# Will this change to a Trainium2 kernel pass its check?

The kernel runs 3 model parts in a row (dinov, qwen, clip) on the 8 cores of one Trainium2 chip. It is written with Tile and Bass and kept as a source tree under src/, which a build step joins into one file. The check builds it, runs it in the instruction-level simulator with the race detector on, and compares the outputs with a reference. The source before the change passes.

## The change

~~~diff
--- a/src/clip/stages.py
+++ b/src/clip/stages.py
@@ -67,8 +67,10 @@
 def clip_input(program):
     segment = program.arena.segment("clip.x_in")
     rows = [segment.tile(bf16(P, DIM), name=f"rows_{ch.name}") for ch in CHUNKS]
+    cores = lambda die: [GROUP * die + r for r in range(GROUP)]
+    block = lambda ch, j: rows[ch.index][BLK * j : BLK * (j + 1), :]
     wanted = [
-        (ch.row0 + BLK * (2 * j + die), rows[ch.index][BLK * j : BLK * (j + 1), :], [GROUP * die + r for r in range(GROUP)])
+        (ch.row0 + BLK * (2 * j + die), block(ch, j), cores(die))
         for ch in CHUNKS for j in range(ch.n // BLK) for die in range(DIES)
     ]
     return HandOver(program.exchange, wanted, rows)
--- a/src/common/arena.py
+++ b/src/common/arena.py
@@ -1,5 +1,6 @@
 from src.common.banks import BankSet, HeldBanks
 from src.common.basics import BANK_BYTES, BF16, F32, I32, PSUM_BANKS
+from src.common.memory import BANKS, BUFS, check, SEGMENTS
 ALIGN = 32
 _SIZES = {BF16: 2, F32: 4, I32: 4}
 class Kind:
@@ -18,7 +19,7 @@
     def __init__(self, start, each, bufs):
         self.start, self.each, self.bufs, self.turn = start, each, bufs, 0
 class Segment:
-    def __init__(self, arena, name, *ranges, bufs=1):
+    def __init__(self, arena, name, ranges, bufs):
         self.arena, self.name, self.ranges, self.bufs = arena, name, ranges, bufs
         self._next = [start for start, _ in ranges]
         self._slots = {}
@@ -41,23 +42,23 @@
         slot.turn += 1
         return self.arena.sbuf.tile(kind.shape, kind.dtype, name=name, offset=at)
 class Arena:
-    def __init__(self, tc, stack, segments, banks):
+    def __init__(self, tc, stack):
         self.tc = tc
         room = (tc.nc.sbuf_top - tc.nc.sbuf_base) // ALIGN * ALIGN
-        for name, (ranges, _) in segments.items():
+        for name, ranges in SEGMENTS.items():
             for start, end in ranges:
-                assert 0 <= start < end <= room and start % ALIGN == end % ALIGN == 0, f"{name}: {start} to {end} of {room}"
-        self._plan, self._banks = segments, banks
+                aligned = start % ALIGN == end % ALIGN == 0
+                assert aligned and 0 <= start < end <= room, f"{name}: {start} to {end} of {room}"
+        check()
         self.sbuf = stack.enter_context(tc.sbuf_pool(name="sbuf", bufs=1))
         self.psum = stack.enter_context(tc.psum_pool(name="psum", bufs=1))
         self.segments = {}
     def segment(self, name):
         if name not in self.segments:
-            ranges, bufs = self._plan[name]
-            self.segments[name] = Segment(self, name, *ranges, bufs=bufs)
+            self.segments[name] = Segment(self, name, SEGMENTS[name], BUFS.get(name, 1))
         return self.segments[name]
     def banks(self, name, held=False):
-        return (HeldBanks if held else BankSet)(self, self._banks[name])
+        return (HeldBanks if held else BankSet)(self, BANKS[name])
     def bank(self, bank, kind, name):
         n = -(-kind.width // BANK_BYTES)
         assert 0 <= bank and bank + n <= PSUM_BANKS, name
--- a/src/common/layer.py
+++ b/src/common/layer.py
@@ -2,7 +2,6 @@
 from src.common.constants import Constants, Vectors
 from src.common.counting import Counters
 from src.common.exchange import Exchange
-from src.common.memory import BANKS, check, SEGMENTS
 from src.common.stream import Stream
 class Layer:
     name = None
@@ -25,9 +24,8 @@
         return self.stream.next(count, after=self.last_matmul, **how)
 class Program:
     def __init__(self, tc, stack):
-        check()
         self.tc = tc
-        self.arena = Arena(tc, stack, SEGMENTS, BANKS)
+        self.arena = Arena(tc, stack)
         self.exchange = Exchange(tc)
         self.stream = Stream(tc)
         self.counters = Counters(tc)
--- a/src/common/memory.py
+++ b/src/common/memory.py
@@ -1,46 +1,58 @@
-def stack(at, end, /, **sizes):
-    out = {}
-    for name, size in sizes.items():
-        out[name] = ((at, at + size),)
-        at += size
-    assert at <= end, f"{at - end} bytes too many"
-    return out
-def segments(layer, bufs=(), **ranges):
-    bufs = dict(bufs)
-    return {f"{layer}.{name}": (tuple(r), bufs.get(name, 1)) for name, r in ranges.items()}
+from src.common import layer
 TOP = 212832
-SEGMENTS = (
-    {"constants": (((0, 1536),), 1)}
-    | segments("dinov", **stack(1536, 15488, const=13952))
-    | segments("dinov", w_raw=[(15488, 24704)], w_raw_v=[(27776, 32384)], w_hidden=[(15488, 64640), (110208, 159360)])
-    | segments("dinov", w_o=[(TOP - 36864, TOP)], w_down=[(TOP - 36864, TOP), (15488, 27776)])
-    | segments("dinov", (("ln1_chunk", 2),), **stack(64640, TOP - 36864, att=75104, x_in=22656, ln1=6912, ln1_chunk=6464))
-    | segments("dinov", **stack(139744, TOP - 36864, exps=33952))
-    | segments("dinov", (("gate", 3),), late=[(64640, 96896)], **stack(159360, 168288, ln2=5472, gate=3456))
-    | segments("dinov", (("final", 3),), rows=[(53888, 60032)], final=[(103040, 103904)])
-    | segments(
-        "qwen", (("work", 2), ("small", 2)),
-        landing=[(1536, 9216), (158752, 166432), (205152, TOP)],
-        w_down=[(169504, 175648), (9216, 27648), (166432, 169504)],
-        w_first=[(27776, 52352)],
-        **stack(52352, 158752, send=7680, hid=5760, pt=4800, state=21024, small=2176, work=10240, w_att=43008, const=5952, work1=5760),
-        early_send=[(52352, 53888)],
-        **stack(60032, 70592, early_hid=5760, early_pt=4800),
-        start=[(166432, 169504)],
-        junk=[(9216, 12288)],
-        x_in=[(169504, 175648)],
-        w_second=[(175968, 205152)],
-    )
-    | segments(
-        "clip", (("temp", 2),),
-        keep=[(1536, 27776), (143456, 175968), (201568, TOP), (98816, 104032)],
-        w_up=[(27776, 53376)],
-        temp=[(53376, 65792), (68864, 98816), (65792, 68864)],
-        **stack(104032, 143456, x_in=7680, w_att=28160, loads=3584),
-        w_down=[(175968, 201568)],
-        start=[(175968, 183648)],
-    )
-)
+_PROGRAM = {"constants": [(0, 1536)]}
+_DINOV = {
+    "const": [(1536, 15488)],
+    "w_raw": [(15488, 24704)],
+    "w_raw_v": [(27776, 32384)],
+    "w_hidden": [(15488, 64640), (110208, 159360)],
+    "w_o": [(175968, TOP)],
+    "w_down": [(175968, TOP), (15488, 27776)],
+    "att": [(64640, 139744)],
+    "x_in": [(139744, 162400)],
+    "ln1": [(162400, 169312)],
+    "ln1_chunk": [(169312, 175776)],
+    "exps": [(139744, 173696)],
+    "late": [(64640, 96896)],
+    "ln2": [(159360, 164832)],
+    "gate": [(164832, 168288)],
+    "final": [(103040, 103904)],
+    "rows": [(53888, 60032)],
+}
+_QWEN = {
+    "x_in": [(169504, 175648)],
+    "const": [(147040, 152992)],
+    "w_att": [(104032, 147040)],
+    "w_first": [(27776, 52352)],
+    "w_second": [(175968, 205152)],
+    "w_down": [(169504, 175648), (9216, 27648), (166432, 169504)],
+    "landing": [(1536, 9216), (158752, 166432), (205152, TOP)],
+    "state": [(70592, 91616)],
+    "small": [(91616, 93792)],
+    "work": [(93792, 104032)],
+    "work1": [(152992, 158752)],
+    "send": [(52352, 60032)],
+    "hid": [(60032, 65792)],
+    "pt": [(65792, 70592)],
+    "start": [(166432, 169504)],
+    "junk": [(9216, 12288)],
+    "early_send": [(52352, 53888)],
+    "early_hid": [(60032, 65792)],
+    "early_pt": [(65792, 70592)],
+}
+_CLIP = {
+    "x_in": [(104032, 111712)],
+    "w_att": [(111712, 139872)],
+    "loads": [(139872, 143456)],
+    "w_up": [(27776, 53376)],
+    "w_down": [(175968, 201568)],
+    "start": [(175968, 183648)],
+    "keep": [(1536, 27776), (143456, 175968), (201568, TOP), (98816, 104032)],
+    "temp": [(53376, 65792), (68864, 98816), (65792, 68864)],
+}
+_LAYERS = {"dinov": _DINOV, "qwen": _QWEN, "clip": _CLIP}
+SEGMENTS = _PROGRAM | {f"{layer}.{name}": r for layer, table in _LAYERS.items() for name, r in table.items()}
+BUFS = {"dinov.ln1_chunk": 2, "dinov.gate": 3, "dinov.final": 3, "qwen.work": 2, "qwen.small": 2, "clip.temp": 2}
 BANKS = {
     "dinov.ln1": {"turned0": 0, "turned1": 1, "q01": (2, 3), "k01": (4, 5), "qk2": (6, 7)},
     "dinov.att": {"score0": 0, "score1": 2, "acc": 4, "side": 7},
@@ -49,7 +61,7 @@
     "qwen.held": {"mlp": range(4), "pairs": (4, 5), "others": (6, 7)},
     "clip.all": {"mm": range(3), "s": (3, 4), "t": (5, 6), "warm": 7},
 }
-_QWEN = "send hid pt state small work const work1 landing w_second"
+_MLP = "qwen: send hid pt state small work const work1 landing w_first w_second"
 PHASES = {
     "dinov, LN1": "dinov: const w_raw w_raw_v att x_in ln1 ln1_chunk w_o",
     "dinov, attention": "dinov: const w_hidden.0 att exps w_o",
@@ -57,19 +69,19 @@
     "dinov, down": "dinov: const late w_down rows final qwen: early_send const w_att start x_in",
     "qwen, first attention": "qwen: early_send early_hid early_pt state small work w_att const work1 start junk x_in "
     "landing w_first dinov: rows",
-    "qwen, MLPs": f"qwen: {_QWEN} w_att w_first w_down",
-    "qwen, last MLP": f"qwen: {_QWEN} w_first w_down clip: x_in w_att loads",
+    "qwen, MLPs": f"{_MLP} w_att w_down",
+    "qwen, last MLP": f"{_MLP} clip: x_in w_att loads",
     "clip": "clip: keep w_up temp x_in w_att loads w_down",
 }
 def check():
     for phase, names in PHASES.items():
-        taken, layer = [(*SEGMENTS["constants"][0][0], "constants")], None
+        taken, layer = [(*SEGMENTS["constants"][0], "constants")], None
         for name in names.split():
             if name.endswith(":"):
                 layer = name[:-1]
                 continue
             name, _, first = name.partition(".")
-            ranges = SEGMENTS[f"{layer}.{name}"][0]
+            ranges = SEGMENTS[f"{layer}.{name}"]
             taken += [(start, end, f"{layer}.{name}") for start, end in (ranges[:1] if first else ranges)]
         taken.sort()
         for (_, end, one), (start, _, other) in zip(taken, taken[1:]):
--- a/src/dinov/guard.py
+++ b/src/dinov/guard.py
@@ -113,9 +113,8 @@
             exact_tile(k, at, q, keys, pool)
         for h in range(H):
             unsafe = pool.tile(f32(P, 1), name="x_unsafe")
-            nc.vector.tensor_scalar(
-                out=unsafe[:], in0=k.safe[:, 3 - h // 2 : 4 - h // 2], scalar1=-1.0, scalar2=1.0, op0=ALU.mult, op1=ALU.add
-            )
+            safe = k.safe[:, 3 - h // 2 : 4 - h // 2]
+            nc.vector.tensor_scalar(out=unsafe[:], in0=safe, scalar1=-1.0, scalar2=1.0, op0=ALU.mult, op1=ALU.add)
             part = k.mix_exact[:, h * NT : (h + 1) * NT, :]
             nc.vector.tensor_scalar_mul(part, part, unsafe[:])
 
--- a/src/dinov/plan.py
+++ b/src/dinov/plan.py
@@ -65,12 +65,12 @@
 WO_UNITS = (4, 6, 8, 10, 12, 14, 16, 23, 26, 27, 28, 29)
 TURN_A = (3, 4)
 V2_LATE = (5, 6, 7, 8)
+V_FIRST = 3
+WARM = 9
 OUT_CHUNKS = ((0, 2, 0), (0, 2, 1), (2, 2, 0), (2, 2, 1), (4, 1, 0), (4, 1, 1), (5, 1, 0), (5, 1, 1))
 AHEAD = 5
 CAST_PIECES = (slice(0, 7), slice(7, KT))
 LN2_PIECES = (slice(0, 7), slice(7, KT))
 LN2_STEPS = (1, 3, 5)
 SPLIT = 8
-V_FIRST = 3
-WARM = 9
 
--- a/src/qwen/config.py
+++ b/src/qwen/config.py
@@ -69,7 +69,8 @@
     block = lambda layer, i: w.loads(layer, "w_gate", "w_up", columns=FBLOCKS[i])
     queries = w.loads(1, "w_q")
     return [
-        Load("g_a", lambda: k.gain0, lambda tile: [(tile[:], gain)]), *w.loads(0, "w_k", "w_v", "w_q", "w_o"), *block(0, 0), *block(0, 1), *block(0, 2),
+        Load("g_a", lambda: k.gain0, lambda tile: [(tile[:], gain)]),
+        *w.loads(0, "w_k", "w_v", "w_q", "w_o"), *block(0, 0), *block(0, 1), *block(0, 2),
         *block(0, 3), *w.loads(0, "w_down"), *w.loads(1, "w_k", "w_v"), *queries,
         *w.loads(1, "w_o"), *block(1, 0), *block(1, 1), *block(1, 2), *block(1, 3), *w.loads(1, "w_down"),
     ]
~~~

## Review

The change turns the segment plan of memory.py into literal tables, drops the helpers stack and segments, and adds an import of layer inside memory.py. The first question is how src/build.py joins the modules, and what it does with an import.

~~~text
$ cat -n src/build.py | sed -n '1,80p'
1	"""Joins the modules under src/ into the graded kernel file: python src/build.py [output file].
2	
3	The modules import each other as usual, by full path: "from src.common.arena import place", "from src.common import arena".
4	The walk starts at src/main.py. In the joined file each module's top-level names get the module's path as a prefix, so two
5	modules may use the same name. Not supported: "import *", imports of src modules inside a function, look-ups of a
6	module's names by string (globals(), getattr on a module), assignments to another module's names.
7	"""
8	import ast
9	import json
10	import sys
11	from pathlib import Path
12	
13	SRC = Path(__file__).resolve().parent
14	NAME = (SRC / "NAME").read_text().strip()
15	FUNCS = (ast.FunctionDef, ast.AsyncFunctionDef, ast.Lambda)
16	COMPS = (ast.ListComp, ast.SetComp, ast.DictComp, ast.GeneratorExp)
17	
18	
19	def path_of(module):
20	    return SRC.parent / (module.replace(".", "/") + ".py")
21	
22	
23	def bound(nodes):
24	    """Names that these statements bind in their own scope."""
25	    out, todo = set(), list(nodes)
26	    while todo:
27	        n = todo.pop()
28	        if isinstance(n, (ast.FunctionDef, ast.AsyncFunctionDef, ast.ClassDef)):
29	            out.add(n.name)
30	        elif isinstance(n, (ast.Import, ast.ImportFrom)):
31	            out |= {(a.asname or a.name).split(".")[0] for a in n.names}
32	        elif isinstance(n, COMPS):
33	            todo += [x for x in ast.walk(n) if isinstance(x, ast.NamedExpr)]
34	        elif not isinstance(n, ast.Lambda):
35	            if isinstance(n, ast.Name) and not isinstance(n.ctx, ast.Load):
36	                out.add(n.id)
37	            if isinstance(n, (ast.ExceptHandler, ast.MatchAs, ast.MatchStar)) and n.name:
38	                out.add(n.name)
39	            todo += ast.iter_child_nodes(n)
40	    return out
41	
42	
43	class Module:
44	    def __init__(self, name):
45	        self.name, self.text = name, path_of(name).read_text()
46	        self.tree = ast.parse(self.text, str(path_of(name)))
47	        self.prefix = "" if name == "src.main" else name.removeprefix("src.").replace(".", "_") + "__"
48	        self.names, self.modules, self.drop, self.edits, self.strong, self.futures = {}, {}, [], [], set(), []
49	        for n in ast.walk(self.tree):
50	            ours = isinstance(n, ast.ImportFrom) and (n.level or (n.module or "").split(".")[0] == "src")
51	            ours = ours or isinstance(n, ast.Import) and any(a.name.split(".")[0] == "src" for a in n.names)
52	            if ours and (n not in self.tree.body or getattr(n, "level", 0)):
53	                sys.exit(f"{path_of(name)}:{n.lineno}: import src modules at the top of the file, by full path")
54	            if ours:
55	                self.drop.append(n)
56	                for a in n.names:
57	                    if isinstance(n, ast.Import):
58	                        if not a.asname:
59	                            sys.exit(f"{path_of(name)}:{n.lineno}: write 'import {a.name} as x'")
60	                        self.modules[a.asname] = a.name
61	                    elif path_of(f"{n.module}.{a.name}").exists():
62	                        self.modules[a.asname or a.name] = f"{n.module}.{a.name}"
63	                    else:
64	                        self.names[a.asname or a.name] = (n.module, a.name, n.lineno)
65	            elif isinstance(n, ast.ImportFrom) and n.module == "__future__":
66	                self.drop.append(n)
67	        self.own = bound(n for n in self.tree.body if n not in self.drop)
68	        self.imports = list(dict.fromkeys([m for m, _, _ in self.names.values()] + list(self.modules.values())))
69	
70	    def resolve(self, name, at):
71	        if name in self.own:
72	            return self.name, self.prefix + name
73	        if name not in self.names:
74	            sys.exit(f"{at}: {self.name} has no name {name}")
75	        module, there, line = self.names[name]
76	        return load(module).resolve(there, f"{path_of(self.name)}:{line}")
77	
78	    def edit(self, line, col, old, new):
79	        if new != old:
80	            self.edits.append((line, col, old, new))
~~~

Lines 43 to 68 collect the imported modules and names per file and record an import of a src module in self.modules. Lines 1 to 80 did not show the ordering. Question: how do the next lines rewrite names and treat comprehension scopes?

~~~text
$ cat -n src/build.py | sed -n '80,159p'
80	            self.edits.append((line, col, old, new))
81	
82	    def visit(self, n, scopes, top):
83	        """scopes: the local names of the enclosing functions; top: whether n runs when the module is loaded."""
84	        local = lambda name: any(name in s for s in scopes)
85	        at = f"{path_of(self.name)}:{getattr(n, 'lineno', 0)}"
86	        if isinstance(n, ast.Attribute) and isinstance(n.value, ast.Name) and n.value.id in self.modules and not local(n.value.id):
87	            assert isinstance(n.ctx, ast.Load) and n.lineno == n.end_lineno, f"{at}: not supported"
88	            home, new = load(self.modules[n.value.id]).resolve(n.attr, at)
89	            self.edits.append((n.lineno, n.col_offset, n.end_col_offset, new))
90	            top and self.strong.add(home)
91	            return
92	        if isinstance(n, ast.Name):
93	            if not local(n.id) and (n.id in self.own or n.id in self.names):
94	                home, new = self.resolve(n.id, at)
95	                self.edit(n.lineno, n.col_offset, n.id, new)
96	                top and self.strong.add(home)
97	            return
98	        if isinstance(n, (ast.Import, ast.ImportFrom)):
99	            if not scopes and self.prefix:
100	                for a in n.names:
101	                    short = (a.asname or a.name).split(".")[0]
102	                    if a.asname or "." not in a.name:
103	                        self.edits.append((a.lineno, a.col_offset, a.end_col_offset, f"{a.name} as {self.prefix}{short}"))
104	                    else:
105	                        self.edits.append((a.lineno, a.col_offset, a.end_col_offset, f"{a.name}, {short} as {self.prefix}{short}"))
106	            return
107	        if isinstance(n, ast.Global):
108	            self.edits.append((n.lineno, n.col_offset, n.end_col_offset, "global " + ", ".join(self.prefix + x for x in n.names)))
109	            return
110	        if isinstance(n, (ast.FunctionDef, ast.AsyncFunctionDef, ast.ClassDef)) and not local(n.name) and n.name in self.own:
111	            line = self.text.split("\n")[n.lineno - 1].encode()
112	            self.edit(n.lineno, line.index(n.name.encode(), line.index(b"class " if isinstance(n, ast.ClassDef) else b"def ", n.col_offset) + 4), n.name, self.prefix + n.name)
113	        if isinstance(n, FUNCS):
114	            a = n.args
115	            args = [*a.posonlyargs, *a.args, *a.kwonlyargs, *filter(None, (a.vararg, a.kwarg))]
116	            outer = [*a.defaults, *filter(None, a.kw_defaults), *getattr(n, "decorator_list", ())]
117	            outer += [x for x in (*(y.annotation for y in args), getattr(n, "returns", None)) if x]
118	            for x in outer:
119	                self.visit(x, scopes, top)
120	            body = n.body if isinstance(n.body, list) else [n.body]
121	            mine = bound(body) | {x.arg for x in args}
122	            mine -= {g for x in ast.walk(n) if isinstance(x, ast.Global) for g in x.names}
123	            inner = [s for s in scopes if not isinstance(s, frozenset)] + [mine]
124	            for x in body:
125	                self.visit(x, inner, False)
126	        elif isinstance(n, ast.ClassDef):
127	            for x in (*n.bases, *n.keywords, *n.decorator_list):
128	                self.visit(x, scopes, top)
129	            for x in n.body:
130	                self.visit(x, [*scopes, frozenset(bound(n.body))], top)
131	        elif isinstance(n, COMPS):
132	            self.visit(n.generators[0].iter, scopes, top)
133	            mine = {x.id for g in n.generators for x in ast.walk(g.target) if isinstance(x, ast.Name)}
134	            inner = [s for s in scopes if not isinstance(s, frozenset)] + [mine]
135	            for x in ast.iter_child_nodes(n):
136	                if x is n.generators[0]:
137	                    for y in (x.target, *x.ifs):
138	                        self.visit(y, inner, top)
139	                else:
140	                    self.visit(x, inner, top)
141	        else:
142	            for x in ast.iter_child_nodes(n):
143	                self.visit(x, scopes, top)
144	
145	    def joined(self):
146	        lines = [x.encode() for x in self.text.rstrip("\n").split("\n")]
147	        for line, col, old, new in sorted(set(self.edits), reverse=True):
148	            end = old if isinstance(old, int) else col + len(old.encode())
149	            lines[line - 1] = lines[line - 1][:col] + new.encode() + lines[line - 1][end:]
150	        for n in self.drop:
151	            lines[n.lineno - 1 : n.end_lineno] = [b""] * (n.end_lineno - n.lineno + 1)
152	        return [x.decode() for x in lines]
153	
154	
155	LOADED = {}
156	
157	
158	def load(name):
159	    if name not in LOADED:
~~~

Lines 82 to 143 prefix each module's top-level names and leave names that a comprehension binds alone, so layer in the new dict comprehension of memory.py stays local there. Question: how do lines 158 onward walk and sort the modules, and is a circle among imports fatal?

~~~text
$ cat -n src/build.py | sed -n '155,234p'
155	LOADED = {}
156	
157	
158	def load(name):
159	    if name not in LOADED:
160	        if not path_of(name).exists():
161	            sys.exit(f"no such module: {name}")
162	        LOADED[name] = Module(name)
163	        for m in LOADED[name].imports:
164	            load(m)
165	    return LOADED[name]
166	
167	
168	def main():
169	    load("src.main")
170	    for m in LOADED.values():
171	        for n in m.tree.body:
172	            if n not in m.drop:
173	                m.visit(n, [], True)
174	
175	    def needs(a, b, seen):  # whether loading a needs b loaded first
176	        seen.add(a)
177	        return any(x == b or (x not in seen and needs(x, b, seen)) for x in LOADED[a].strong - {a})
178	
179	    order, begun = [], set()
180	
181	    def place(name):
182	        begun.add(name)
183	        m = LOADED[name]
184	        for x in (*m.imports, *sorted(m.strong)):
185	            if x not in begun and (x in m.strong or not any(needs(x, y, set()) for y in begun - set(order))):
186	                place(x)
187	        order.append(name)
188	
189	    for name in ["src.main", *LOADED]:
190	        if name not in begun:
191	            place(name)
192	    out, where = ['"""Built by src/build.py from the modules under src/: edit those."""', "from __future__ import annotations"], []
193	    for name in order:
194	        out.append(f"# ---- {name}")
195	        where.append((len(out), name.replace(".", "/") + ".py"))
196	        out += LOADED[name].joined()
197	    target = Path(sys.argv[1]) if len(sys.argv) > 1 else SRC.parent / f"tile_{NAME}.py"
198	    text = "\n".join(out) + "\n"
199	    compile(text, str(target), "exec")
200	    target.write_text(text)
201	    Path("lines_" + target.name + ".json").write_text(json.dumps(where))
202	    print(f"{target.name}: {len(order)} modules, {len(out)} lines")
203	
204	
205	if __name__ == "__main__":
206	    main()
~~~

Lines 184 to 191 of src/build.py skip a weak import whose load needs a module begun but not yet placed, and place the rest, so a circle of weak imports is not fatal there. Question: how does the class Segment in arena.py use its ranges and bufs, and does any use depend on a tuple?

~~~text
$ cat -n src/common/arena.py | sed -n '1,75p'
1	from src.common.banks import BankSet, HeldBanks
2	from src.common.basics import BANK_BYTES, BF16, F32, I32, PSUM_BANKS
3	ALIGN = 32
4	_SIZES = {BF16: 2, F32: 4, I32: 4}
5	class Kind:
6	    def __init__(self, shape, dtype):
7	        self.shape, self.dtype = list(shape), dtype
8	        self.width = _SIZES[dtype]
9	        for dim in shape[1:]:
10	            self.width *= dim
11	def bf16(*shape):
12	    return Kind(shape, BF16)
13	def f32(*shape):
14	    return Kind(shape, F32)
15	def i32(*shape):
16	    return Kind(shape, I32)
17	class _Slot:
18	    def __init__(self, start, each, bufs):
19	        self.start, self.each, self.bufs, self.turn = start, each, bufs, 0
20	class Segment:
21	    def __init__(self, arena, name, *ranges, bufs=1):
22	        self.arena, self.name, self.ranges, self.bufs = arena, name, ranges, bufs
23	        self._next = [start for start, _ in ranges]
24	        self._slots = {}
25	    def _take(self, size, name):
26	        for i, (_, end) in enumerate(self.ranges):
27	            at = self._next[i]
28	            if at + size <= end:
29	                self._next[i] += size
30	                return at
31	        left = [end - at for at, (_, end) in zip(self._next, self.ranges)]
32	        raise AssertionError(f"{self.name}: no room for {name}, which takes {size} bytes of {left}")
33	    def tile(self, kind, name, tag=None, bufs=None, room=0):
34	        slot = self._slots.get(tag or name)
35	        if slot is None:
36	            bufs = bufs or self.bufs
37	            each = -(-max(kind.width, room) // ALIGN) * ALIGN
38	            slot = self._slots[tag or name] = _Slot(self._take(each * bufs, name), each, bufs)
39	        assert kind.width <= slot.each, f"{self.name}: {name} is too large for its slot"
40	        at = slot.start + slot.turn % slot.bufs * slot.each
41	        slot.turn += 1
42	        return self.arena.sbuf.tile(kind.shape, kind.dtype, name=name, offset=at)
43	class Arena:
44	    def __init__(self, tc, stack, segments, banks):
45	        self.tc = tc
46	        room = (tc.nc.sbuf_top - tc.nc.sbuf_base) // ALIGN * ALIGN
47	        for name, (ranges, _) in segments.items():
48	            for start, end in ranges:
49	                assert 0 <= start < end <= room and start % ALIGN == end % ALIGN == 0, f"{name}: {start} to {end} of {room}"
50	        self._plan, self._banks = segments, banks
51	        self.sbuf = stack.enter_context(tc.sbuf_pool(name="sbuf", bufs=1))
52	        self.psum = stack.enter_context(tc.psum_pool(name="psum", bufs=1))
53	        self.segments = {}
54	    def segment(self, name):
55	        if name not in self.segments:
56	            ranges, bufs = self._plan[name]
57	            self.segments[name] = Segment(self, name, *ranges, bufs=bufs)
58	        return self.segments[name]
59	    def banks(self, name, held=False):
60	        return (HeldBanks if held else BankSet)(self, self._banks[name])
61	    def bank(self, bank, kind, name):
62	        n = -(-kind.width // BANK_BYTES)
63	        assert 0 <= bank and bank + n <= PSUM_BANKS, name
64	        return self.psum.tile(kind.shape, kind.dtype, name=name, tag=f"bank{bank}x{n}", offset=bank * BANK_BYTES)
~~~

In arena.py, lines 22 to 31 only store ranges and iterate over them, so a list serves like a tuple. Question: which lines of src/ name the memory module, the constructors or module-style imports?

~~~text
$ grep -rnE 'SEGMENTS|common\.memory|from src\.[a-z_.]* import .*\b(layer|memory|check|arena|Arena|Segment)\b|from src\.common import|Segment\(|Arena\(|arena\.(_|sbuf|psum|segments)|\bProgram\b' src
src/main.py:2:from src.common.layer import Program
src/main.py:13:        run_program(Program(tc, stack), {layer: of_layer(layer) for layer in ("dinov", "qwen", "clip")}, outs)
src/common/layer.py:1:from src.common.arena import Arena
src/common/layer.py:5:from src.common.memory import BANKS, check, SEGMENTS
src/common/layer.py:26:class Program:
src/common/layer.py:30:        self.arena = Arena(tc, stack, SEGMENTS, BANKS)
src/common/arena.py:42:        return self.arena.sbuf.tile(kind.shape, kind.dtype, name=name, offset=at)
src/common/arena.py:57:            self.segments[name] = Segment(self, name, *ranges, bufs=bufs)
src/common/memory.py:12:SEGMENTS = (
src/common/memory.py:66:        taken, layer = [(*SEGMENTS["constants"][0][0], "constants")], None
src/common/memory.py:72:            ranges = SEGMENTS[f"{layer}.{name}"][0]
src/dinov/plan.py:21:_SEGMENTS = {"w_q": "w_raw", "w_k": "w_raw", "w_v": "w_raw_v", "w_gate": "w_hidden", "w_up": "w_hidden"}
src/dinov/plan.py:37:    return Weights(_PIECES, lambda name, i, piece: k.segment(_SEGMENTS.get(name, name)), parts)
src/build.py:3:The modules import each other as usual, by full path: "from src.common.arena import place", "from src.common import arena".
~~~

No line outside memory.py, arena.py and layer.py names the plan. Question: what do the whole original memory.py plan, BANKS, PHASES and check hold, and do the old stack sums equal the new literals?

~~~text
$ cat -n src/common/memory.py | sed -n '1,78p'
1	def stack(at, end, /, **sizes):
2	    out = {}
3	    for name, size in sizes.items():
4	        out[name] = ((at, at + size),)
5	        at += size
6	    assert at <= end, f"{at - end} bytes too many"
7	    return out
8	def segments(layer, bufs=(), **ranges):
9	    bufs = dict(bufs)
10	    return {f"{layer}.{name}": (tuple(r), bufs.get(name, 1)) for name, r in ranges.items()}
11	TOP = 212832
12	SEGMENTS = (
13	    {"constants": (((0, 1536),), 1)}
14	    | segments("dinov", **stack(1536, 15488, const=13952))
15	    | segments("dinov", w_raw=[(15488, 24704)], w_raw_v=[(27776, 32384)], w_hidden=[(15488, 64640), (110208, 159360)])
16	    | segments("dinov", w_o=[(TOP - 36864, TOP)], w_down=[(TOP - 36864, TOP), (15488, 27776)])
17	    | segments("dinov", (("ln1_chunk", 2),), **stack(64640, TOP - 36864, att=75104, x_in=22656, ln1=6912, ln1_chunk=6464))
18	    | segments("dinov", **stack(139744, TOP - 36864, exps=33952))
19	    | segments("dinov", (("gate", 3),), late=[(64640, 96896)], **stack(159360, 168288, ln2=5472, gate=3456))
20	    | segments("dinov", (("final", 3),), rows=[(53888, 60032)], final=[(103040, 103904)])
21	    | segments(
22	        "qwen", (("work", 2), ("small", 2)),
23	        landing=[(1536, 9216), (158752, 166432), (205152, TOP)],
24	        w_down=[(169504, 175648), (9216, 27648), (166432, 169504)],
25	        w_first=[(27776, 52352)],
26	        **stack(52352, 158752, send=7680, hid=5760, pt=4800, state=21024, small=2176, work=10240, w_att=43008, const=5952, work1=5760),
27	        early_send=[(52352, 53888)],
28	        **stack(60032, 70592, early_hid=5760, early_pt=4800),
29	        start=[(166432, 169504)],
30	        junk=[(9216, 12288)],
31	        x_in=[(169504, 175648)],
32	        w_second=[(175968, 205152)],
33	    )
34	    | segments(
35	        "clip", (("temp", 2),),
36	        keep=[(1536, 27776), (143456, 175968), (201568, TOP), (98816, 104032)],
37	        w_up=[(27776, 53376)],
38	        temp=[(53376, 65792), (68864, 98816), (65792, 68864)],
39	        **stack(104032, 143456, x_in=7680, w_att=28160, loads=3584),
40	        w_down=[(175968, 201568)],
41	        start=[(175968, 183648)],
42	    )
43	)
44	BANKS = {
45	    "dinov.ln1": {"turned0": 0, "turned1": 1, "q01": (2, 3), "k01": (4, 5), "qk2": (6, 7)},
46	    "dinov.att": {"score0": 0, "score1": 2, "acc": 4, "side": 7},
47	    "dinov.mlp": {f"b{i}": i for i in range(8)},
48	    "dinov.down": {"down": range(5), "turned": (5, 6)},
49	    "qwen.held": {"mlp": range(4), "pairs": (4, 5), "others": (6, 7)},
50	    "clip.all": {"mm": range(3), "s": (3, 4), "t": (5, 6), "warm": 7},
51	}
52	_QWEN = "send hid pt state small work const work1 landing w_second"
53	PHASES = {
54	    "dinov, LN1": "dinov: const w_raw w_raw_v att x_in ln1 ln1_chunk w_o",
55	    "dinov, attention": "dinov: const w_hidden.0 att exps w_o",
56	    "dinov, hidden tiles": "dinov: const w_hidden late ln2 gate w_down.0 qwen: x_in",
57	    "dinov, down": "dinov: const late w_down rows final qwen: early_send const w_att start x_in",
58	    "qwen, first attention": "qwen: early_send early_hid early_pt state small work w_att const work1 start junk x_in "
59	    "landing w_first dinov: rows",
60	    "qwen, MLPs": f"qwen: {_QWEN} w_att w_first w_down",
61	    "qwen, last MLP": f"qwen: {_QWEN} w_first w_down clip: x_in w_att loads",
62	    "clip": "clip: keep w_up temp x_in w_att loads w_down",
63	}
64	def check():
65	    for phase, names in PHASES.items():
66	        taken, layer = [(*SEGMENTS["constants"][0][0], "constants")], None
67	        for name in names.split():
68	            if name.endswith(":"):
69	                layer = name[:-1]
70	                continue
71	            name, _, first = name.partition(".")
72	            ranges = SEGMENTS[f"{layer}.{name}"][0]
73	            taken += [(start, end, f"{layer}.{name}") for start, end in (ranges[:1] if first else ranges)]
74	        taken.sort()
75	        for (_, end, one), (start, _, other) in zip(taken, taken[1:]):
76	            assert end <= start, f"{phase}: {one} and {other} share bytes"
~~~

The sums agree: 52352+7680+5760+4800+21024+2176+10240+43008+5952 and work1 of 5760 gives 158752, 64640+75104+22656+6912+6464 gives 175776, and 104032+7680+28160+3584 gives 143456, as in the new tables. The file arena.py line 44 takes segments and banks as arguments from layer.py line 30. Question: which names does the rest of layer.py still use after the import of BANKS, check and SEGMENTS is dropped?

~~~text
$ cat -n src/common/layer.py | sed -n '1,60p'
1	from src.common.arena import Arena
2	from src.common.constants import Constants, Vectors
3	from src.common.counting import Counters
4	from src.common.exchange import Exchange
5	from src.common.memory import BANKS, check, SEGMENTS
6	from src.common.stream import Stream
7	class Layer:
8	    name = None
9	    def __init__(self, program, ins, out):
10	        self.tc, self.nc = program.tc, program.tc.nc
11	        self.arena, self.exchange, self.stream = program.arena, program.exchange, program.stream
12	        self.constants, self.counters = program.constants, program.counters
13	        self.ident, self.ones, self.zeros = self.constants.ident, self.constants.ones, self.constants.zeros
14	        self.ins, self.out = ins, out
15	        self.vector = Vectors()
16	        self.last_matmul = None
17	    def segment(self, name):
18	        return self.arena.segment(f"{self.name}.{name}")
19	    def rotations(self, name):
20	        return self.arena.banks(f"{self.name}.{name}")
21	    def make(self, segment, **tiles):
22	        for name, kind in tiles.items():
23	            setattr(self, name, self.segment(segment).tile(kind, name))
24	    def load_next(self, count=1, **how):
25	        return self.stream.next(count, after=self.last_matmul, **how)
26	class Program:
27	    def __init__(self, tc, stack):
28	        check()
29	        self.tc = tc
30	        self.arena = Arena(tc, stack, SEGMENTS, BANKS)
31	        self.exchange = Exchange(tc)
32	        self.stream = Stream(tc)
33	        self.counters = Counters(tc)
34	        self.constants = Constants(tc.nc, self.arena.segment("constants"))
~~~

memory.py lines 1 to 76 run, builtins aside, only their own names at load, and layer.py itself runs no foreign name at load. Question: does clip_input hold the same order of values around the new lambdas?

~~~text
$ cat -n src/clip/stages.py | sed -n '1,78p'
1	from src.common.arena import bf16, f32
2	from src.common.basics import P
3	from src.common.exchange import HandOver
4	from src.common.planner import Cost, interleave
5	from src.clip.attention import attend
6	from src.clip.comms import all_gather, open_exchanges, RINGS, RINGS_KV, scatter_partials, send_cost, swap
7	from src.clip.config import BLK, CHUNKS, DIES, DIM, GROUP, LAYERS, MT
8	from src.clip.ffn import ffn_down, ffn_up
9	from src.clip.norm import add_bias, layer_norm, reduce_partials
10	from src.clip.output import finish
11	from src.clip.plan import BLOCK, PLANNED, PRIORITY, PSUM_BUFS
12	from src.clip.project import line_up, make_attention_tiles, project_k, project_out, project_q, project_v
13	from src.clip.setup import (
14	    first_norm, first_residual, load_first_gains, load_masks, load_vectors, make_constants, make_startup_tile,
15	    spread_first_gains, spread_rest,
16	)
17	from src.clip.weights import load_list, make_weights, weight_stream
18	_TP = ("core_b", "hbm")
19	def clip_spec():
20	    cols = (None, None, _TP)
21	    return {
22	        "w_q": cols, "w_k": cols, "w_v": cols, "w_up": cols,
23	        "b_q": (None, _TP), "b_k": (None, _TP), "b_v": (None, _TP), "b_up": (None, _TP),
24	        "w_o": (None, _TP, None), "w_down": (None, _TP, None),
25	    }
26	def make_stream_tiles(k):
27	    for ch in CHUNKS:
28	        for which in ("a", "m"):
29	            k.tile(f"h{which}_{ch.name}", bf16(P, GROUP, MT, ch.own))
30	            k.tile(f"recv{which}_{ch.name}", bf16(P, GROUP - 1, MT, ch.own))
31	    k.tile("yall", bf16(P, len(CHUNKS), DIES, DIM))
32	def chunk_stream(k, ch):
33	    name = ch.name
34	    yield from first_norm(k, ch)
35	    yield from first_residual(k, ch)
36	    yield from add_bias(k, ch, 0, "b_o")
37	    for l in range(LAYERS):
38	        yield from line_up(k, ch, l)
39	        yield from project_k(k, ch, l)
40	        yield send_cost(("k", l, name), ch, RINGS_KV)
41	        swap(k, ch, l, 0)
42	        yield from project_v(k, ch, l)
43	        yield send_cost(("v", l, name), ch, RINGS_KV)
44	        swap(k, ch, l, 1)
45	        yield from project_q(k, ch, l)
46	        yield from attend(k, ch, l)
47	        yield from project_out(k, ch, l)
48	        yield send_cost(("po", l, name), ch, RINGS)
49	        scatter_partials(k, ch, "a")
50	        yield from reduce_partials(k, ch, "a", ("po", l, name))
51	        yield from layer_norm(k, ch, l, 1)
52	        yield send_cost(("hm", l, name), ch, RINGS)
53	        all_gather(k, ch, "m")
54	        yield from add_bias(k, ch, l, "b_down")
55	        yield from ffn_up(k, ch, l, ("hm", l, name))
56	        yield from ffn_down(k, ch, l)
57	        yield send_cost(("pd", l, name), ch, RINGS)
58	        scatter_partials(k, ch, "m")
59	        yield from reduce_partials(k, ch, "m", ("pd", l, name))
60	        if l + 1 < LAYERS:
61	            yield from layer_norm(k, ch, l + 1, 0)
62	            yield send_cost(("ha", l + 1, name), ch, RINGS)
63	            all_gather(k, ch, "a")
64	            yield from add_bias(k, ch, l + 1, "b_o")
65	            yield Cost(("pool", 0.0), needs=[("ha", l + 1, name)])
66	    yield from finish(k, ch)
67	def clip_input(program):
68	    segment = program.arena.segment("clip.x_in")
69	    rows = [segment.tile(bf16(P, DIM), name=f"rows_{ch.name}") for ch in CHUNKS]
70	    wanted = [
71	        (ch.row0 + BLK * (2 * j + die), rows[ch.index][BLK * j : BLK * (j + 1), :], [GROUP * die + r for r in range(GROUP)])
72	        for ch in CHUNKS for j in range(ch.n // BLK) for die in range(DIES)
73	    ]
74	    return HandOver(program.exchange, wanted, rows)
75	def clip_loads(k):
76	    k.w = make_weights(k)
77	    return load_list(k)
78	def prepare_clip(k):
~~~

In arena.py line 42 each tile gets name and offset but no tag. Question: do any module-level statements in src/ take arena objects at load, so that the order of modules with memory.py ahead of arena.py could fail?

~~~text
$ grep -rnE '^[A-Za-z_]+ = .*(bf16|f32|i32|Arena|Layer|Program|Segment)\(|^class .*\(|^@' src
src/qwen/first.py:7:class FirstAttention(Attention):
src/qwen/config.py:41:class Qwen(Layer):
src/qwen/project.py:42:class LateNorm(Norm):
src/qwen/attention.py:7:class Attention(Projections):
src/clip/config.py:18:@dataclass(frozen=True)
src/clip/config.py:30:class Clip(Layer):
src/dinov/config.py:22:class Dinov(Layer):
~~~

The search shows only the classes with a base name Layer, Attention, Projections or Norm, and a dataclass decorator; layer.py itself runs no foreign name at load.

## Verdict

1. The change writes the segment plan as literal tables, moves buffer counts into BUFS, lets arena.py import both, and rewords expressions elsewhere.
2. Shared bytes: before, stack in memory.py (lines 1 to 7) summed sizes. The sums give the new literals: dinov 64640+75104=139744, +22656=162400, +6912=169312, +6464=175776; qwen 52352 up to 158752; clip 104032 up to 143456; 212832-36864=175968. Range order is kept, so _take (arena.py 25 to 30) places tiles alike.
3. Buffer counts: ln1_chunk 2, gate 3, final 3, work 2, small 2, temp 2, as in lines 17 to 35; others 1. Slot turns stay.
4. check loses w_down in "qwen, last MLP"; that weakens an assertion and moves no tile. The other phases keep their sets.
5. Circular import, the heaviest risk: memory.py imports layer, layer imports arena, arena imports memory. build.py 184 to 187 blocks solely on names used at load; memory.py uses its own, and layer.py uses none. The comprehension's layer is local (lines 131 to 140), so the circle is harmless.
6. Removed names: the grep shows the plan used in memory.py, arena.py and layer.py, all updated. BANKS is unchanged.
7. clip_input, guard.py 116 and qwen/config.py 72 evaluate the same values, in guard.py with the slice of k.safe now taken ahead of unsafe[:]; V_FIRST and WARM stay 3 and 9. No wait, semaphore or queue changes.

Forecast: passes.

## The check

~~~text
tile_stack_dinov_qwen_clip.py: 49 modules, 3729 lines
Relative error of output 0 in the simulator: 2.994e-03
Relative error of output 1 in the simulator: 6.161e-03
Relative error of output 2 in the simulator: 6.236e-03
1 passed
~~~

## What the pass rests on

The check passed, with relative errors from 2.994e-03 to 6.236e-03. The changed plan holds buffer counts in BUFS, which decide, where a call gives no bufs of its own, when a repeated tag or name reuses bytes. Question: which tiles lie in the segments work and small, and who makes them?

~~~text
$ grep -rnE 'gpool|ln1_chunk|"final"|chunk_pool|\.work\.tile|k\.small\.tile|\.final' src
src/qwen/down.py:42:    scratch = k.work.tile(f32(P, 4, cols), name="parts", tag="sm")
src/qwen/down.py:54:        t = k.small.tile(f32(P, m1 - m0, OWN), name="late_sum", tag="late_sum")
src/qwen/first.py:24:            k.small.tile(f32(PAIR, 1), name=f"{name}{x}", tag=name)
src/qwen/project.py:20:        self.part[m0] = part = k.small.tile(bf16(P, OWN), name="sq_sum", tag="sq_sum")
src/qwen/project.py:35:        scratch = lambda name: k.small.tile(f32(P, OWN), name=f"rs_{name}_{self.tag}", tag=f"rs_{name}", bufs=1)[:]
src/qwen/project.py:51:        log = k.small.tile(f32(P, OWN), name="late_ln", tag="n_r")
src/qwen/gate.py:26:        self.th = k.work.tile(f32(P, CHUNK), name="th", tag="th")[0 : self.n]
src/qwen/gate.py:28:            scaled = k.work.tile(f32(P, CHUNK), name="scaled", tag="sm")[0 : self.n]
src/qwen/gate.py:74:        th = k.work.tile(f32(P, CHUNK), name="th", tag="th")[0 : parts[1], 0:cols]
src/qwen/gate.py:76:            scaled = k.work.tile(f32(P, CHUNK), name="scaled", tag="sm")[0 : parts[1], 0:cols]
src/qwen/attention.py:38:        sm = k.work.tile(f32(P, 2, CHUNK), name="sm", tag="sm")
src/qwen/attention.py:39:        shift = k.small.tile(f32(P, 1), name="shift", tag="shift")
src/qwen/attention.py:49:        pr = k.work.tile(bf16(P, 2 * CHUNK), name="pr", tag="pr")
src/qwen/attention.py:50:        total = k.small.tile(f32(P, 1), name="total", tag="total")
src/qwen/attention.py:58:        inv = k.small.tile(f32(P, 1), name="inv", tag="inv")
src/common/memory.py:14:    "ln1_chunk": [(169312, 175776)],
src/common/memory.py:19:    "final": [(103040, 103904)],
src/common/memory.py:55:BUFS = {"dinov.ln1_chunk": 2, "dinov.gate": 3, "dinov.final": 3, "qwen.work": 2, "qwen.small": 2, "clip.temp": 2}
src/common/memory.py:66:    "dinov, LN1": "dinov: const w_raw w_raw_v att x_in ln1 ln1_chunk w_o",
src/dinov/stages.py:64:    ln_pool, gpool, ps = k.segment("ln2"), k.segment("gate"), k.rotations("mlp")
src/dinov/stages.py:66:        oproj_ln2_gate_up(k, ln_pool, gpool, ps, start_loads, after_wo)
src/dinov/stages.py:70:            gate_up_tile(k, f, [0, 1, 2, 3], gpool, accs)
src/dinov/stages.py:82:    mlp_down(k, k.segment("final"), ps, ps, steps, plan)
src/dinov/qk.py:36:    squares_pool, pool = k.segment("ln1"), k.segment("ln1_chunk")
src/dinov/oproj.py:49:def oproj_ln2_gate_up(k, pool, gpool, ps, start_loads, after_wo):
src/dinov/oproj.py:81:        gate_up_store(k, f, [0], gpool, accs)
src/dinov/oproj.py:83:        gate_up_tile(k, f, sets, gpool, [bank((1, 2, 3, 4, 5, 6, 7)[i % 7])])
~~~

The list shows first.py line 24 as a maker of small tiles with one tag for several names, beside attention.py lines 39 to 58 for small and work. Question: which such tiles do the objects of first.py hold?

~~~text
$ cat -n src/qwen/first.py | sed -n '1,80p'
1	from src.common.arena import bf16, f32
2	from src.common.basics import ACTF, ALU, P, repeat
3	from src.common.compute import turn
4	from src.common.norm import by_feature, rsqrt_by_exp
5	from src.qwen.attention import Attention
6	from src.qwen.config import D, HALF, KT, OWN, PAIR
7	class FirstAttention(Attention):
8	    def __init__(self, k, x):
9	        super().__init__(k, 0, x)
10	        self.ps_q, self.q_bias, self.q_products, self.ps_rope = {}, {}, {}, {}
11	    def transpose_rows(self):
12	        k, nc, x = self.k, self.k.nc, self.x
13	        rows = k.xrow[x].rearrange("t (p k) -> t k p", k=KT)
14	        self.ps_x = k.banks.take(bf16(P, KT, PAIR), f"ps_h{x}")
15	        turn(nc, k.ident, ((self.ps_x[:, kt, :], rows[:, kt, :]) for kt in range(KT)))
16	    def gains(self, b):
17	        k = self.k
18	        tokens = self.ps_x[:, :, b * OWN : (b + 1) * OWN]
19	        by_feature(k.nc.vector, k.hp[:, self.x, b], tokens, k.gain0[:], ALU.mult)
20	        k.banks.used(self.ps_x, 2)
21	    def statistics(self):
22	        k, nc, x = self.k, self.k.nc, self.x
23	        total, log, self.r = (
24	            k.small.tile(f32(PAIR, 1), name=f"{name}{x}", tag=name)
25	            for name in ("fn_ss", "fn_ln", "fn_r")
26	        )
27	        nc.scalar.activation(k.junk[:], k.xrow[x], ACTF.Square, accum_out=total[:])
28	        rsqrt_by_exp(nc, self.r[:], total[:], log[:], k.eps[0:PAIR], 1.0 / D)
29	    def diagonal(self):
30	        k = self.k
31	        region = ("early_pt", "early_send")[self.x]
32	        self.diag = k.segment(region).tile(f32(PAIR, PAIR), name=f"fn_diag{self.x}")
33	        k.nc.vector.tensor_scalar(
34	            self.diag[:], k.ident[0:PAIR, 0:PAIR], self.r[:], None, op0=ALU.mult
35	        )
36	    def spread_scales(self):
37	        k = self.k
38	        self.ps_rms = k.banks.take(f32(P, PAIR), f"ps_rms{self.x}")
39	        k.nc.tensor.matmul(self.ps_rms[:], k.ones32[:], self.diag[:], start=True, stop=True)
40	    def tables(self):
41	        k, x = self.k, self.x
42	        self.rcs = k.segment("early_hid").tile(f32(P, 2, PAIR), name=f"rcs{x}")
43	        k.nc.vector.tensor_tensor(
44	            self.rcs[:], k.cs[:, :, x, :], repeat(self.ps_rms[:], 1, 2), op=ALU.mult
45	        )
46	        k.banks.used(self.ps_rms, 2)
47	    def copy_scales(self):
48	        k = self.k
49	        self.rms = k.const.tile(f32(P, PAIR), name=f"rms{self.x}")
50	        k.nc.scalar.copy(self.rms[:], self.ps_rms[:])
51	        k.banks.used(self.ps_rms, 2)
52	    def residual(self):
53	        k, nc, x = self.k, self.k.nc, self.x
54	        ps = k.banks.take(bf16(P, KT, OWN), f"ps_x{x}")
55	        turn(nc, k.ident, ((ps[:, kt, :], k.xrow[x][0:OWN, kt * P : (kt + 1) * P]) for kt in range(KT)))
56	        nc.scalar.copy(k.xt[x][:], ps[:])
57	        k.banks.give(ps)
58	    def _column(self, name, m, ps, kts, start, stop):
59	        k = self.k
60	        h = lambda kt: k.hp[:, self.x, :, kt, :]
61	        k.last_matmul = k.w.project(
62	            k.nc, ps, 0, name, m * P, h, kts, start=start, stop=stop, skip_group_check=True
63	        )
64	    def project(self, name):
65	        ps = self.k.banks.take(f32(P, PAIR), f"ps_{name}{self.x}")
66	        self._column(name, 0, ps[:], range(KT), True, True)
67	        setattr(self, f"ps_{name}", ps)
68	    def project_part(self, h, i):
69	        if i == 0:
70	            self.ps_q[h] = self.k.banks.take(f32(P, HALF, PAIR), f"ps_q{self.x}{h}")
71	        for kt in range(4 * i, 4 * i + 4):
72	            for m in range(HALF):
73	                self._column(
74	                    "w_q", h * HALF + m, self.ps_q[h][:, m], [kt], kt == m == 0, kt == KT - 1
75	                )
76	    def _products(self, ps, n, tag):
77	        k = self.k
78	        out = k.work1.tile(bf16(P, 2, n, PAIR), name=f"{tag}_cs", tag=f"{tag}_cs")
79	        k.nc.vector.tensor_tensor(
80	            out[:], repeat(ps, 1, 2), repeat(self.rcs[:], 2, n), op=ALU.mult
~~~

The segment qwen.small has 2 buffers in BUFS of memory.py line 55. Question: where does src/qwen create FirstAttention objects?

~~~text
$ grep -rnE 'FirstAttention|FirstNorm|First[A-Z][a-z]+\(|first_norm|\.rstd|\.gain\(|\.norm\(' src/qwen
src/qwen/stages.py:9:from src.qwen.first import FirstAttention
src/qwen/stages.py:50:    att = [FirstAttention(k, x) for x in range(2)]
src/qwen/first.py:7:class FirstAttention(Attention):
src/qwen/project.py:17:        by_feature(nc.vector, self.xg[:, m0:m1, :], xt[:, m0:m1, :], self.gain(m0, m1), ALU.mult)
src/qwen/project.py:47:        by_feature(nc.vector, self.out[:, m0:m1, :], xt[:, m0:m1, :], self.gain(m0, m1), ALU.mult)
~~~

Both objects of stages.py line 50 take fn_r from small under one tag, and first.py line 34 reads self.r in diagonal. Lines 1 to 80 did not show the order of calls. Question: how does stages.py run the steps of the first and the second object?

~~~text
$ cat -n src/qwen/stages.py | sed -n '10,89p'
10	from src.qwen.gate import join_last_columns
11	from src.qwen.plan import BESIDE, FIRST, FIRST_B, FIRST_LOADS, LAST, LAST_COLUMNS, LOADS, REDUCES
12	from src.qwen.project import LateNorm, Norm
13	from src.qwen.steps import mlp, steps_of
14	def qwen_input(program):
15	    rows = program.arena.segment("qwen.x_in").tile(bf16(PAIR, 2, D), name="xrow")
16	    wanted = [
17	        (x * CHUNK + (core ^ b) * OWN, rows[b * OWN : (b + 1) * OWN, x, :], [core])
18	        for core in range(N_CORES) for x in range(2) for b in range(2)
19	    ]
20	    return HandOver(program.exchange, wanted, [rows])
21	def start_qwen(k, handed, rows_before):
22	    k.rows_before = rows_before
23	    k.xrow = [handed.tiles[0][:, x, :] for x in range(2)]
24	    k.obuf = [k.nc.dram_tensor(f"obuf{x}", [OWN, 7 * D], BF16).ap() for x in range(2)]
25	    k.work1, k.work, k.small = (k.segment(name) for name in ("work1", "work", "small"))
26	    k.banks = k.arena.banks("qwen.held", held=True)
27	    both = lambda segment, name, kind: [k.segment(segment).tile(kind, name=f"{name}{x}") for x in range(2)]
28	    k.xt = both("state", "xt", f32(P, KT, OWN))
29	    k.qt = both("state", "qt", bf16(P, HCOLS + 8))
30	    k.yrecv = both("state", "yrecv", bf16(P, OCOLS))
31	    k.hall = both("landing", "hall", bf16(P, N_CORES, OCOLS))
32	    k.make(
33	        "state", hp=bf16(P, 2, 2, KT, OWN), kv=bf16(P, 2, 4, 2, PAIR), vb=bf16(P, 2 * CHUNK),
34	        vt=bf16(P, 5, P), mix=bf16(P, HCOLS), ysend=bf16(P, OCOLS), hs=bf16(P, KT, OWN),
35	        late=f32(P, OWN), late_all=f32(P, N_CORES, OWN),
36	    )
37	    k.make("landing", recv=bf16(P, N_CORES, OCOLS))
38	    handed.arrived("x")
39	    also = [part.landing for part in rows_before]
40	    k.exchange.open([k.kv, k.hp, *k.yrecv, *k.hall, k.late_all, k.recv, *also], 34)
41	    for x in range(2):
42	        k.nc.vector.memset(k.qt[x][:], 0.0)
43	def first_attention(k):
44	    named = {
45	        "O": lambda: k.load_next(FIRST_LOADS), "Y": lambda: k.exchange.to_rank0(*k.rows_before),
46	        "CA": lambda: make_rope_tables(k, 0), "CB": lambda: make_rope_tables(k, 1),
47	        "V0": lambda: spread_vectors(k, 0), "V1": lambda: spread_vectors(k, 1), "MK": lambda: make_masks(k),
48	    }
49	    named |= {f"W{n}": lambda n=n: warm_up(k, n) for n in range(1, 10)}
50	    att = [FirstAttention(k, x) for x in range(2)]
51	    for x, prefix in enumerate("AB"):
52	        norm = (Norm if x else LateNorm)(k, x, "g_m", 0, k.hs[:], f"m0{x}", urgent=not x)
53	        k.b_steps = steps_of(att[x], norm)
54	        named |= {f"{prefix}.{name}": step for name, step in k.b_steps.items()}
55	    Steps(named).run(FIRST)
56	    for part in k.rows_before:
57	        k.exchange.settle(kind=part.kind)
58	def first_mlps(k):
59	    def beside(layer, x, attention):
60	        late = layer == 0 and x == 0
61	        reduces = {f"R{i}": (lambda i=i: reduce_down(k, x, 4 * i, 4 * i + 4, late)) for i in range(2)}
62	        return attention | {"wl": lambda: join_last_columns(k, layer), "L": k.load_next} | reduces
63	    def second_attention(x):
64	        return steps_of(Attention(k, 1, x), Norm(k, x, "g_m", 1, k.hs[:], f"m1{x}"))
65	    k.banks.start_mlps()
66	    k.make("send", send=bf16(P, N_CORES, OCOLS))
67	    k.make("hid", hid=bf16(P, FT, CHUNK))
68	    plan = merge(FIRST_B, LOADS[0], REDUCES, LAST_COLUMNS)
69	    mlp(k, 0, 0, beside(0, 0, k.b_steps), plan, sections=((4, 8),), ahead=3, first=4)
70	    mlp(k, 0, 1, beside(0, 1, second_attention(0)), merge(BESIDE, LOADS[1], REDUCES))
71	    mlp(k, 1, 0, beside(1, 0, second_attention(1)), merge(BESIDE, LOADS[2], REDUCES, LAST_COLUMNS))
72	def last_mlp(k, next_input, ahead, beside):
73	    k.orow = k.segment("pt").tile(bf16(OWN, D), name="orow", tag="pt")
74	    a, b = (Finish(k, x) for x in range(2))
75	    k.next_input = next_input
76	    k.exchange.open([k.hall[0], k.obuf[0], *k.next_input.tiles], 20)
77	    groups = ((0, 4), (4, 7), (7, 10), (10, 12))
78	    received = k.recv
79	    def reduce_last_of_a():
80	        later, k.recv = k.recv, received
81	        reduce_down(k, 0, 8, 12)
82	        k.recv = later
83	    def send_a():
84	        a.hand_on(0, 12)
85	        k.exchange.to_rank0(a.output_rows())
86	    steps = {"r2": reduce_last_of_a, "A": send_a} | ahead
87	    for i in range(3):
88	        m0, m1 = 4 * i, 4 * i + 4
89	        steps[f"c{i}"] = lambda m0=m0, m1=m1: a.round_off(m0, m1)
~~~

In stages.py lines 50 to 55 run both objects' steps by FIRST, prefixed A and B; the lines read did not give the order. Question: in which order does FIRST place A's steps?

~~~text
$ grep -rnE 'A\.|B\.|FIRST|statistics|diagonal|tables|copy_scales' src/qwen
src/qwen/stages.py:7:from src.qwen.constants import make_masks, make_rope_tables, spread_vectors, warm_up
src/qwen/stages.py:11:from src.qwen.plan import BESIDE, FIRST, FIRST_B, FIRST_LOADS, LAST, LAST_COLUMNS, LOADS, REDUCES
src/qwen/stages.py:45:        "O": lambda: k.load_next(FIRST_LOADS), "Y": lambda: k.exchange.to_rank0(*k.rows_before),
src/qwen/stages.py:46:        "CA": lambda: make_rope_tables(k, 0), "CB": lambda: make_rope_tables(k, 1),
src/qwen/stages.py:55:    Steps(named).run(FIRST)
src/qwen/stages.py:68:    plan = merge(FIRST_B, LOADS[0], REDUCES, LAST_COLUMNS)
src/qwen/first.py:21:    def statistics(self):
src/qwen/first.py:29:    def diagonal(self):
src/qwen/first.py:40:    def tables(self):
src/qwen/first.py:47:    def copy_scales(self):
src/qwen/constants.py:7:from src.common.constants import diagonal, load_of_core, rows_of, Vector, VectorTable
src/qwen/constants.py:11:def _mask_tables():
src/qwen/constants.py:22:def load_tables(k):
src/qwen/constants.py:36:    tri, blk = _mask_tables()
src/qwen/constants.py:44:    diagonal(nc, k.swap, -64, 64)
src/qwen/constants.py:51:    table = k.vector.tables[i]
src/qwen/constants.py:57:def make_rope_tables(k, x):
src/qwen/constants.py:94:    load_tables(k)
src/qwen/gate.py:99:FIRST_PIECES = ((0, 3), (3, 6), (6, 9), (9, 12))
src/qwen/gate.py:100:FIRST_TILES = 3
src/qwen/gate.py:102:    tiles = [GateUp(k, layer, x, f, work_banks=f == 2) for f in range(FIRST_TILES)]
src/qwen/gate.py:103:    i = -2 * FIRST_TILES * len(FIRST_PIECES)
src/qwen/gate.py:104:    for k0, k1 in FIRST_PIECES:
src/qwen/gate.py:108:                if i == -2 * FIRST_TILES * len(FIRST_PIECES):
src/qwen/plan.py:1:FIRST_LOADS = 3 + 8
src/qwen/plan.py:2:FIRST = """
src/qwen/plan.py:3:W9 W1 A.xt A.gb A.sq W1 CA A.ga W1 A.dg W1 A.sp V0 A.kp O A.vp A.tb A.kb A.kB A.rm
src/qwen/plan.py:4:A.kc A.kr B.xt W1 A.vm W1 A.vb B.sq A.kk A.qb1 A.rs A.q00 B.gb A.qB1 W2 B.ga B.dg
src/qwen/plan.py:5:A.q01 A.qb0 B.q00 B.kp A.sk CB B.kb B.sp B.rm B.vp B.tb B.kB B.q10 B.kc B.kr B.vm B.vb
src/qwen/plan.py:6:B.kk A.q02 A.qc0 B.qb0 A.q10 V1 A.qB0 A.q11 B.qb1 A.qr0 MK A.qe0 B.q01 A.s0 A.m0 A.q12
src/qwen/plan.py:7:A.qc1 A.s1 B.q02 B.q11 A.e0 A.qr1 A.qe1 A.m1 A.e1 B.qB0 B.q12 B.sk Y A.s2 A.z0 B.qc0
src/qwen/plan.py:8:B.qr0 A.t0 W1 A.m2 A.s3 A.z1 A.t1 A.m3 B.qe0 W1 B.qB1 B.qc1 A.e2 W1 A.c0 A.vc A.e3
src/qwen/plan.py:9:A.z2 B.rs A.vt A.z3 A.t2 A.C1 B.qr1 A.t3 W1 B.s0 A.C2 A.c3 B.m0 B.qe1 A.av B.s1 B.vc
src/qwen/plan.py:10:B.e0 B.m1 B.e1 B.s2 B.z0 B.m2 A.o0 B.t0 B.s3 B.c0 B.z1 B.m3 B.e2 A.o1 B.t1 W1 B.e3 W1
src/qwen/plan.py:11:B.z2 B.z3 W1 B.t2 B.c1 B.t3 B.C3 B.c2 B.vt W1 B.av A.a0 A.n1a A.G0 A.a1 A.G1 A.n1b
src/qwen/plan.py:12:A.G2 A.G3 B.o0 A.n2a A.n2b A.n3 B.o1 W3
src/qwen/plan.py:14:FIRST_B = {6: "a0 n1a a1 n1b", 9: "n2a n2b n3 g0 g1"}
src/qwen/steps.py:4:from src.qwen.gate import FIRST_PIECES, FIRST_TILES, first_tiles, GateUp, gather_h, LastGateUp
src/qwen/steps.py:28:    for i, (m0, m1) in enumerate(FIRST_PIECES):
src/qwen/steps.py:34:            "sq": att.statistics, "dg": att.diagonal, "sp": att.spread_scales,
(42 lines in all)
~~~

In FIRST of qwen/plan.py, lines 8 to 11 put A.m2, then A.m3, then A.e2, and A.e3 ahead of A.z2, so steps of A numbered 2 and 3 are interleaved there. The looks did not print which function of attention.py each letter runs. Question: does the kernel fail if qwen.work has one buffer in BUFS?

The count 2 for qwen.work, which the change moved into BUFS and which Segment takes from there, gives successive tiles of the tag sm or pr two places in turn. The list FIRST starts A.m3 ahead of A.e2 and A.e3 ahead of A.z2, so two tiles of one tag are likely live together. With a count of 1 the second tile lies on the first, likely waits for its release, and that release likely follows work behind the second tile, which should be a deadlock at the build.

~~~diff
--- a/src/common/memory.py
+++ b/src/common/memory.py
@@ -52,7 +52,7 @@
 }
 _LAYERS = {"dinov": _DINOV, "qwen": _QWEN, "clip": _CLIP}
 SEGMENTS = _PROGRAM | {f"{layer}.{name}": r for layer, table in _LAYERS.items() for name, r in table.items()}
-BUFS = {"dinov.ln1_chunk": 2, "dinov.gate": 3, "dinov.final": 3, "qwen.work": 2, "qwen.small": 2, "clip.temp": 2}
+BUFS = {"dinov.ln1_chunk": 2, "dinov.gate": 3, "dinov.final": 3, "qwen.work": 1, "qwen.small": 2, "clip.temp": 2}
 BANKS = {
     "dinov.ln1": {"turned0": 0, "turned1": 1, "q01": (2, 3), "k01": (4, 5), "qk2": (6, 7)},
     "dinov.att": {"score0": 0, "score1": 2, "acc": 4, "side": 7},
~~~

Deadlock at the build: Tile's scheduler likely reports a wait for a tile slot for a work tile named sm or pr of the first Qwen attention, before the 8 cores run.

~~~text
tile_stack_dinov_qwen_clip.py: 49 modules, 3729 lines
Relative error of output 0 in the simulator: 2.994e-03
Relative error of output 1 in the simulator: 6.161e-03
Relative error of output 2 in the simulator: 6.236e-03
1 passed
~~~

With one buffer for qwen.work the kernel passed with the same errors, so that count is no guard against failure here. The literal ranges themselves remain, and clip.start appears in no entry of PHASES. Question: what does the check print if clip.start lies on the bytes 0 to 1536 of zeros, ident and ones?

The literal range of clip.start, from 175968 to 183648, keeps the start tile of CLIP off the constants zeros, ident and ones at bytes 0 to 1536, and PHASES lists no entry for clip.start, so check cannot notice an overlap. Placed at 0, the tile should wait for the release of the constants, whose last uses likely lie in CLIP work that needs what the start tile likely feeds. That cycle should end as a deadlock at the build.

~~~diff
--- a/src/common/memory.py
+++ b/src/common/memory.py
@@ -46,7 +46,7 @@
     "loads": [(139872, 143456)],
     "w_up": [(27776, 53376)],
     "w_down": [(175968, 201568)],
-    "start": [(175968, 183648)],
+    "start": [(0, 7680)],
     "keep": [(1536, 27776), (143456, 175968), (201568, TOP), (98816, 104032)],
     "temp": [(53376, 65792), (68864, 98816), (65792, 68864)],
 }
~~~

Deadlock at the build: Tile's scheduler likely reports a wait for the slot of CLIP's start tile, held by zeros, ident or ones, before the 8 cores run.

~~~text
tile_stack_dinov_qwen_clip.py: 49 modules, 3729 lines
E   concourse.bass_interp.DeadlockException: Deadlock detected!
E   Tile startup_15467 (needed by I-15742, InstTensorScalarPtr from src/common/norm.py:12) is waiting for a slot of tag 'offset=0 bytes=7680 bufs=1 align_bytes=32' of pool 'sbuf' (bufs=1); live tiles on the bytes of that tag's free slots: ha_a_15468, hm_a_15470, ident_101, ones_102, recva_a_15469.
E   If tiles on the same bytes must be live at the same time, give one of them other bytes, for example with offset= or a larger ring window.
Core 0 deadlocked waiting for tile slot startup_15467 (space=SB, bytes=983040, tag=Some("offset=0 bytes=7680 bufs=1 align_bytes=32_sbuf_95")) in I-15742
(cores stuck: [0]; every core's waits and its program are in check.log)
1 failed
~~~

## Why

The change passes because the literal ranges in src/common/memory.py equal the old ranges and stack sums and BUFS repeats the old counts, so Segment in src/common/arena.py gives the same offsets. The passing run agrees but does not isolate this from the other edits. The second try shows that a range matters: with clip.start at 0 to 7680 the build deadlocked, startup_15467 waiting for a slot while ident_101, ones_102, ha_a_15468, hm_a_15470 and recva_a_15469 were live on its bytes; it does not isolate the constants from the other three.

The first try slipped in guessing, from the order in FIRST, that a release follows work behind the second tile: with one buffer for qwen.work the check passed with unchanged errors.

In these runs clip.start held at 175968 and deadlocked at 0, while qwen.work held with two buffers and with one.

Read before the verdict: src/build.py:1-80, src/build.py:80-159, src/build.py:155-234, src/common/arena.py:1-75, src/common/memory.py:1-78, src/common/layer.py:1-60, src/clip/stages.py:1-78.
